# Will this change to a Trainium2 kernel pass its check?

The kernel runs 3 model parts in a row (whispe, codegen350, persimmon) on the 8 cores of one Trainium2 chip. It is written with Tile and Bass and kept as a source tree under src/, which a build step joins into one file. The check builds it, runs it in the instruction-level simulator with the race detector on, and compares the outputs with a reference. The source before the change passes.

## The change

~~~diff
--- a/src/common/ffn.py
+++ b/src/common/ffn.py
@@ -14,8 +14,8 @@
         per = 512 // n
         blocks = h.shape[2]
         for first in range(0, self.hid.shape[1], group):
-            ps = k.banks.f32(self.name, self.bank + first // per, group // per)
-            at = [ps[:, i // per, n * (i % per) : n * (i % per + 1)] for i in range(group)]
+            ps = [k.banks.f32(f"{self.name}{i}", self.bank + first // per + i) for i in range(group // per)]
+            at = [ps[i // per][:, 0, n * (i % per) : n * (i % per + 1)] for i in range(group)]
             for kb in range(blocks):
                 if self.before and first == 0:
                     self.before(kb)
@@ -24,8 +24,8 @@
                         at[i], lhsT=self.w[:, kb, PARTS * m : PARTS * (m + 1)], rhs=h[:, :, kb, :],
                         start=kb == 0 and i % per == 0, stop=kb == blocks - 1, skip_group_check=per > 1,
                     )
-                    if kb == blocks - 1:
-                        self.ready.append((m, at[i]))
+                    if kb == blocks - 1 and i % per == per - 1:
+                        self.ready += [(m - d, at[i - d]) for d in reversed(range(per))]
                     yield
     def step(self, count):
         for _ in range(count):
--- a/src/persimmon/plan.py
+++ b/src/persimmon/plan.py
@@ -9,7 +9,7 @@
 WORK = [
     Buffer("p.z", (64, 1024), BF16, "p.norm", "p.norm"),
     Buffer("p.zl", (128, 8, 32), BF16, "p.norm", "p.up"),
-    Buffer("p.row", (1, 1024), F32, "w.out", "w.out"),
+    Buffer("p.row", (1, 1024), F32, "c.qkv", "c.qkv"),
     Buffer("p.part2", (128, 1024), BF16, "w.up", "c.norm"),
     Buffer("p.relu", (128, 2, 256), F32, "p.up", "p.up"),
     Buffer("p.hid", (128, 8, 256), BF16, "p.up", "p.down"),
--- a/src/schedule.py
+++ b/src/schedule.py
@@ -56,7 +56,8 @@
 def behind_tile(k, j):
     if j:
         w_down.send(k, 0 if j == 1 else j, j + 1)
-        p_fold.weights(k, 3 + j)
+    if j < 3:
+        p_fold.weights(k, 2 + j)
 def nothing():
     pass
 def run(k):
@@ -70,7 +71,7 @@
     c_rotary.tables(k)
     w_out.prepare(k)
     fold = p_fold.Fold(k, 6)
-    fold.step(12)
+    fold.step(4)
     w_out.project(k, w.LEAD, 2)
     fold.step(10)
     w_out.measure(k, w.LEAD)
@@ -79,36 +80,35 @@
     w_out.project(k, w.TRAIL, 0)
     fold.step(10)
     w_out.measure(k, w.TRAIL)
-    fold.turn(4)
-    w_up.start(k, w.LEAD, "e.h0", 4, 2).run()
+    w_up.start(k, w.LEAD, "e.h0", 2, 2).run()
     k.take("p.part2")
     fold_weights(k, range(2))
     w_out.send(k, w.TRAIL, 2, "e.h1", "w.hl1")
     w_out.keep(k, w.TRAIL)
     k.stream.run_behind(p_plan.DOWN_LOADS[:2], k["w.arrived0"])
-    fold_weights(k, range(2, 4))
-    w_down.run(k, LEAD, (2, 4, 6, 2), lambda j: behind_tile(k, j))
-    trail = w_up.start(k, w.TRAIL, "e.h1", 0, 4)
-    trail.run()
+    w_down.run(k, LEAD, (0, 2, 4, 0), lambda j: behind_tile(k, j))
+    w_up.start(k, w.TRAIL, "e.h1", 2, 4).run()
     k.nc.scalar.preload_act_table_set(EXP_SET)
     k.take_rows("w.y", w.MINE)
-    w_hand.total(k, w.LEAD, LEAD, 2)
+    w_hand.total(k, w.LEAD, LEAD, 0)
     c_norm.norm(k)
-    w_down.run(k, TRAIL, (4, 6), lambda j: None)
-    c_norm.send(k, 0)
-    fold_weights(k, range(7, 8))
+    w_down.run(k, TRAIL, (2, 4), lambda j: None)
+    c_norm.send(k, 2)
+    fold_weights(k, range(5, 8))
     w_hand.store(k, w.LEAD)
     c_attend.prepare(k)
     k.take_rows("c.y", c.MINE.stop)
-    warm(k, 7, 24)
-    c_qkv.project(k, 4)
+    fold.step(8)
+    warm(k, 5, 14)
+    c_qkv.project(k, 3)
     k.stream.run_behind(p_plan.DOWN_LOADS[2:], k["c.arrived"])
     w_down.send(k, 4, 6, k["c.arrived"])
     w_hand.to_rank0(k, w.LEAD)
     lead, trail = c_up.start(k, c.LEAD, 0), c_up.start(k, c.TRAIL, 2)
     lead.step(4)
-    c_qkv.turns(k, 2, lambda: lead.step(10))
-    c_qkv.values(k, 4)
+    c_qkv.turns(k, 3, lambda: lead.step(10))
+    c_qkv.values(k, 5)
+    fold.turn(5)
     c_attend.maxima(k, 1, lambda: lead.step(4))
     lead.step(32)
     c_attend.weights(k, 1, lambda: trail.step(6))
~~~

## Review

The first look opens src/schedule.py: in which order do the stages touched by the change run, and which bank arguments do they pass before the change?

~~~text
$ cat -n src/schedule.py | sed -n '1,80p'
1	from src.codegen350 import attend as c_attend
2	from src.codegen350 import config as c
3	from src.codegen350 import down as c_down
4	from src.codegen350 import ffn_up as c_up
5	from src.codegen350 import hand_over as c_hand
6	from src.codegen350 import norm_in as c_norm
7	from src.codegen350 import plan as c_plan
8	from src.codegen350 import qkv as c_qkv
9	from src.codegen350 import rotary as c_rotary
10	from src.common import landing
11	from src.common.norms import EXP_SET
12	from src.common.transpose import warm
13	from src.persimmon import down as p_down
14	from src.persimmon import ffn_up as p_up
15	from src.persimmon import finish as p_finish
16	from src.persimmon import fold as p_fold
17	from src.persimmon import norm_in as p_norm
18	from src.persimmon import plan as p_plan
19	from src.whispe import attend as w_attend
20	from src.whispe import config as w
21	from src.whispe import ffn_down as w_down
22	from src.whispe import ffn_up as w_up
23	from src.whispe import hand_over as w_hand
24	from src.whispe import norm_in as w_norm
25	from src.whispe import out_proj as w_out
26	from src.whispe import plan as w_plan
27	from src.whispe import qkv as w_qkv
28	STAGES = (
29	    "start", "w.norm", "w.qkv", "w.values", "w.attend", "w.out", "w.up", "w.down", "w.hand", "c.norm", "w.late", "c.qkv", 
30	    "c.attend", "c.up", "c.down", "w.last", "c.hand", "p.norm", "c.late", "p.up", "p.down", "p.finish", "end",
31	)
32	LEAD, TRAIL = range(4), range(4, 6)
33	C_LEAD, C_TRAIL = range(2, 4), range(2)
34	def shards():
35	    return {**w_plan.SHARDS, **c_plan.SHARDS, **p_plan.SHARDS}
36	def buffers(tables):
37	    weights = [*w_plan.WEIGHTS, *c_plan.WEIGHTS, *p_plan.WEIGHTS]
38	    return [*tables, *landing.BUFFERS, *weights, *w_plan.WORK, *c_plan.WORK, *p_plan.WORK]
39	def load(k):
40	    group = []
41	    w_norm.load(k)
42	    for one in (w_qkv.load, w_out.load, w_hand.load, c_norm.load, c_hand.load, p_finish.load):
43	        one(k, group)
44	    k.nc.scalar.preload_act_table_set(EXP_SET)
45	    k.stream.run(w_plan.LOADS)
46	    k.stream.small(k.nc.sync, group)
47	    k.stream.run(c_plan.LOADS)
48	    for one in (w_up.load, c_up.load, p_up.load):
49	        one(k)
50	    w_attend.prepare(k)
51	    k.take_rows("w.xl", w.MINE)
52	    k.consts.late()
53	def fold_weights(k, blocks):
54	    for fb in blocks:
55	        p_fold.weights(k, fb)
56	def behind_tile(k, j):
57	    if j:
58	        w_down.send(k, 0 if j == 1 else j, j + 1)
59	        p_fold.weights(k, 3 + j)
60	def nothing():
61	    pass
62	def run(k):
63	    w_norm.run(k, w_qkv.Projections(k).step)
64	    k.stream.run(p_plan.UP_LOADS)
65	    k.local_rows(k["w.xl"], k.ins["whispe_x"], w.TILES)
66	    c_rotary.load(k)
67	    p_norm.load(k)
68	    w_attend.run(k)
69	    k.consts.selectors()
70	    c_rotary.tables(k)
71	    w_out.prepare(k)
72	    fold = p_fold.Fold(k, 6)
73	    fold.step(12)
74	    w_out.project(k, w.LEAD, 2)
75	    fold.step(10)
76	    w_out.measure(k, w.LEAD)
77	    w_out.send(k, w.LEAD, 4, "e.h0", "w.hl0")
78	    w_out.keep(k, w.LEAD)
79	    w_out.project(k, w.TRAIL, 0)
80	    fold.step(10)
~~~

The result showed the stage order and that lines 72 to 80 run the fold on bank 6 among projections on banks 2 and 0. This look asks what the rest of run(k) in src/schedule.py calls after line 80, and with which banks.

~~~text
$ cat -n src/schedule.py | sed -n '80,159p'
80	    fold.step(10)
81	    w_out.measure(k, w.TRAIL)
82	    fold.turn(4)
83	    w_up.start(k, w.LEAD, "e.h0", 4, 2).run()
84	    k.take("p.part2")
85	    fold_weights(k, range(2))
86	    w_out.send(k, w.TRAIL, 2, "e.h1", "w.hl1")
87	    w_out.keep(k, w.TRAIL)
88	    k.stream.run_behind(p_plan.DOWN_LOADS[:2], k["w.arrived0"])
89	    fold_weights(k, range(2, 4))
90	    w_down.run(k, LEAD, (2, 4, 6, 2), lambda j: behind_tile(k, j))
91	    trail = w_up.start(k, w.TRAIL, "e.h1", 0, 4)
92	    trail.run()
93	    k.nc.scalar.preload_act_table_set(EXP_SET)
94	    k.take_rows("w.y", w.MINE)
95	    w_hand.total(k, w.LEAD, LEAD, 2)
96	    c_norm.norm(k)
97	    w_down.run(k, TRAIL, (4, 6), lambda j: None)
98	    c_norm.send(k, 0)
99	    fold_weights(k, range(7, 8))
100	    w_hand.store(k, w.LEAD)
101	    c_attend.prepare(k)
102	    k.take_rows("c.y", c.MINE.stop)
103	    warm(k, 7, 24)
104	    c_qkv.project(k, 4)
105	    k.stream.run_behind(p_plan.DOWN_LOADS[2:], k["c.arrived"])
106	    w_down.send(k, 4, 6, k["c.arrived"])
107	    w_hand.to_rank0(k, w.LEAD)
108	    lead, trail = c_up.start(k, c.LEAD, 0), c_up.start(k, c.TRAIL, 2)
109	    lead.step(4)
110	    c_qkv.turns(k, 2, lambda: lead.step(10))
111	    c_qkv.values(k, 4)
112	    c_attend.maxima(k, 1, lambda: lead.step(4))
113	    lead.step(32)
114	    c_attend.weights(k, 1, lambda: trail.step(6))
115	    c_attend.values(k, 1)
116	    trail.step(32)
117	    lead.store()
118	    trail.store()
119	    k.nc.scalar.preload_act_table_set(EXP_SET)
120	    c_attend.maxima(k, 0, nothing)
121	    c_down.run(k, 2, 0)
122	    c_attend.weights(k, 0, nothing)
123	    c_down.run(k, 3, 2)
124	    c_attend.values(k, 0)
125	    w_hand.total(k, w.TRAIL, TRAIL, 0)
126	    w_hand.store(k, w.TRAIL)
127	    c_down.run(k, 0, 4)
128	    w_hand.to_rank0(k, w.TRAIL)
129	    c_hand.total(k, c.LEAD, C_LEAD, 0)
130	    p_norm.norm(k)
131	    c_down.run(k, 1, 2)
132	    p_norm.send(k, 4)
133	    c_hand.store(k, c.LEAD)
134	    c_hand.to_rank0(k, c.LEAD)
135	    p_up.run(k)
136	    c_hand.total(k, c.TRAIL, C_TRAIL, 6)
137	    c_hand.store(k, c.TRAIL)
138	    c_hand.to_rank0(k, c.TRAIL)
139	    w_hand.to_output(k, w.LEAD, LEAD, k["p.arrived"])
140	    w_hand.to_output(k, w.TRAIL, TRAIL, k["p.arrived"])
141	    c_hand.to_output(k, c.LEAD, C_LEAD, k["p.arrived"])
142	    c_hand.to_output(k, c.TRAIL, C_TRAIL)
143	    p_down.run(k)
144	    p_finish.run(k)
~~~

The result showed the stage order from the third fold step to the end of run(k) in src/schedule.py. This look asks how src/persimmon/fold.py places p.row, its PSUM banks and its steps, turn and weights.

~~~text
$ cat -n src/persimmon/fold.py | sed -n '1,80p'
1	from src.common.types import ALU, F32, PARTS
2	BLOCKS, HALVES = 8, 2
3	def block(k, half, fb):
4	    return k[f"p.wup{2 * half + fb // 4}"][:, fb % 4, :]
5	class Fold:
6	    def __init__(self, k, bank):
7	        self.k, self.row = k, k.banks.pair("p_row", bank)
8	        self.products = self._products()
9	    def _products(self):
10	        k, last = self.k, HALVES * BLOCKS - 1
11	        for i in range(last + 1):
12	            half, fb = divmod(i, BLOCKS)
13	            for n, ps in enumerate(self.row):
14	                k.nc.tensor.matmul(
15	                    ps[:1, 0, :], lhsT=k["p.bm"][:, half, fb : fb + 1], rhs=block(k, half, fb)[:, 512 * n : 512 * (n + 1)],
16	                    start=i == 0, stop=i == last,
17	                )
18	                yield
19	    def step(self, count):
20	        for _ in range(count):
21	            next(self.products, None)
22	    def turn(self, bank):
23	        k, nc, row = self.k, self.k.nc, self.k.take("p.row")
24	        for n, ps in enumerate(self.row):
25	            nc.scalar.copy(out=row[:, 512 * n : 512 * (n + 1)], in_=ps[:1, 0, :])
26	        ps = k.banks.f32("p_column", bank)
27	        for m in range(BLOCKS):
28	            nc.tensor.matmul(
29	                ps[:, 0, m : m + 1], lhsT=row[:, PARTS * m : PARTS * (m + 1)], rhs=k.consts.one[:], start=True, stop=True
30	            )
31	        k.live["p.bias"] = k.small.tile([PARTS, BLOCKS], F32, name="p_bias", bufs=1)
32	        nc.vector.tensor_tensor(out=k["p.bias"][:], in0=ps[:, 0, :BLOCKS], in1=k["p.bup"][:], op=ALU.add)
33	def weights(k, fb):
34	    one, two, part = block(k, 0, fb), block(k, 1, fb), k["p.part2"]
35	    gains = [k["p.gm"][:, half, fb : fb + 1] for half in range(HALVES)]
36	    k.nc.vector.tensor_scalar(out=part[:], in0=two, scalar1=gains[1], scalar2=None, op0=ALU.mult)
37	    k.nc.vector.scalar_tensor_tensor(out=one, in0=one, scalar=gains[0], in1=part[:], op0=ALU.mult, op1=ALU.add)
~~~

fold.py lines 10 to 18 yield 32 products; weights at line 37 writes only the half 0 block, and turn opens p.row and a column bank. This look asks where src/persimmon/plan.py puts p.row, the p.wup buffers and the DOWN_LOADS destinations, and in which stages.

~~~text
$ cat -n src/persimmon/plan.py | sed -n '1,70p'
1	from src.common.arena import Buffer
2	from src.common.stream import Load, whole
3	from src.common.types import AXES, BF16, F32
4	SHARDS = {"persimmon_w_up": (None, AXES), "persimmon_b_up": (AXES,), "persimmon_w_down": (AXES, None)}
5	WEIGHTS = [
6	    *(Buffer(f"p.wup{i}", (128, 4, 1024), BF16, "w.qkv", "p.up") for i in range(4)),
7	    *(Buffer(f"p.wdn{i}", (128, 2, 2048), BF16, ("w.up", "c.qkv")[i // 2], "p.down") for i in range(4)),
8	]
9	WORK = [
10	    Buffer("p.z", (64, 1024), BF16, "p.norm", "p.norm"),
11	    Buffer("p.zl", (128, 8, 32), BF16, "p.norm", "p.up"),
12	    Buffer("p.row", (1, 1024), F32, "w.out", "w.out"),
13	    Buffer("p.part2", (128, 1024), BF16, "w.up", "c.norm"),
14	    Buffer("p.relu", (128, 2, 256), F32, "p.up", "p.up"),
15	    Buffer("p.hid", (128, 8, 256), BF16, "p.up", "p.down"),
16	    Buffer("p.part", (128, 2, 2048), BF16, "p.down", "p.finish"),
17	    Buffer("p.y", (64, 2048), BF16, "p.finish", "p.finish"),
18	]
19	def _up(i):
20	    half, first = i // 2, 4 * (i % 2)
21	    def source(ins):
22	        rows = ins["persimmon_w_up"].rearrange("(h p k) n -> h p k n", h=2, k=8)
23	        return rows[half][:, first : first + 4, :]
24	    return Load(f"p.wup{i}", whole, source)
25	def _down(i):
26	    return Load(f"p.wdn{i}", whole, lambda ins: ins["persimmon_w_down"].rearrange("(m p) n -> p m n", p=128)[:, 2 * i : 2 * i + 2, :])
27	UP_LOADS = [_up(i) for i in range(4)]
28	DOWN_LOADS = [_down(i) for i in range(4)]
~~~

The schedule passes bank numbers to the ffn start calls, and the change rewrites the allocation in src/common/ffn.py. This look asks how src/common/ffn.py allocates, fills and drains its PSUM tiles.

~~~text
$ cat -n src/common/ffn.py | sed -n '1,70p'
1	from src.common.types import ALU, PARTS, SLICE
2	def scale_block(k, h, kb, gain, bias):
3	    at = h[:, :, kb, :]
4	    return k.nc.vector.tensor_scalar(
5	        out=at, in0=at, scalar1=gain[:, kb : kb + 1], scalar2=bias[:, kb : kb + 1], op0=ALU.mult, op1=ALU.add
6	    )
7	class Up:
8	    def __init__(self, k, name, h, w, hid, bank, group, emit, before=None):
9	        self.k, self.name, self.h, self.w, self.hid = k, name, h, w, hid
10	        self.bank, self.group, self.emit, self.before = bank, group, emit, before
11	        self.ready, self.products = [], self._products()
12	    def _products(self):
13	        k, h, n, group = self.k, self.h, 8 * self.h.shape[3], self.group
14	        per = 512 // n
15	        blocks = h.shape[2]
16	        for first in range(0, self.hid.shape[1], group):
17	            ps = k.banks.f32(self.name, self.bank + first // per, group // per)
18	            at = [ps[:, i // per, n * (i % per) : n * (i % per + 1)] for i in range(group)]
19	            for kb in range(blocks):
20	                if self.before and first == 0:
21	                    self.before(kb)
22	                for i, m in enumerate(range(first, first + group)):
23	                    k.nc.tensor.matmul(
24	                        at[i], lhsT=self.w[:, kb, PARTS * m : PARTS * (m + 1)], rhs=h[:, :, kb, :],
25	                        start=kb == 0 and i % per == 0, stop=kb == blocks - 1, skip_group_check=per > 1,
26	                    )
27	                    if kb == blocks - 1:
28	                        self.ready.append((m, at[i]))
29	                    yield
30	    def step(self, count):
31	        for _ in range(count):
32	            next(self.products, None)
33	    def store(self):
34	        split = "p (s j t) -> p s j t"
35	        while self.ready:
36	            m, pre = self.ready.pop(0)
37	            self.emit(m, self.hid[:, m, :].rearrange("p (j s t) -> p s j t", s=8, t=SLICE), pre.rearrange(split, s=8, t=SLICE))
38	    def run(self):
39	        for _ in self.products:
40	            self.store()
41	        self.store()
42	def down_tile(k, name, bank, pairs, j, out):
43	    for n in range(out.shape[1] // 512):
44	        ps, at = k.banks.f32(name, bank + n), slice(512 * n, 512 * (n + 1))
45	        for i, (left, right) in enumerate(pairs):
46	            k.nc.tensor.matmul(
47	                ps[:, 0, :], lhsT=left[:, PARTS * j : PARTS * (j + 1)], rhs=right[:, at], start=i == 0, stop=i == len(pairs) - 1
48	            )
49	        if n % 2:
50	            k.nc.scalar.copy(out=out[:, at], in_=ps[:, 0, :])
51	        else:
52	            k.nc.vector.tensor_copy(out=out[:, at], in_=ps[:, 0, :])
~~~

plan.py gives p.row stages w.out before the change and c.qkv after; p.wup lives from w.qkv to p.up, and p.wdn is separate. The position of p.row depends on the buffer placement. This look asks how src/common/arena.py places a Buffer by its stages.

~~~text
$ cat -n src/common/arena.py | sed -n '1,80p'
1	from dataclasses import dataclass
2	from concourse import mybir
3	ALIGN = 64
4	LIMIT = 190 * 1024
5	@dataclass(frozen=True)
6	class Buffer:
7	    name: str
8	    shape: tuple
9	    dtype: object
10	    born: str
11	    dies: str
12	    @property
13	    def size(self):
14	        n = 4 if self.dtype == mybir.dt.float32 else 2
15	        for d in self.shape[1:]:
16	            n *= d
17	        return -(-n // ALIGN) * ALIGN
18	def pack(buffers, stages):
19	    at = {s: i for i, s in enumerate(stages)}
20	    placed, where = [], {}
21	    for b in buffers:
22	        lo, hi = at[b.born], at[b.dies]
23	        assert lo <= hi, f"{b.name} dies before it is born"
24	        busy = sorted((o, o + s) for o, s, l, h in placed if l <= hi and lo <= h)
25	        spot = 0
26	        for start, end in busy:
27	            if start - spot >= b.size:
28	                break
29	            spot = max(spot, end)
30	        assert spot + b.size <= LIMIT, f"{b.name}: no room at {spot} for {b.size} bytes"
31	        assert b.name not in where, f"{b.name} is listed twice"
32	        placed.append((spot, b.size, lo, hi))
33	        where[b.name] = spot
34	    return where
35	class Arena:
36	    def __init__(self, pool, buffers, stages):
37	        self.pool = pool
38	        self.buffers = {b.name: b for b in buffers}
39	        self.where = pack(buffers, stages)
40	    def take(self, name):
41	        b = self.buffers[name]
42	        return self.pool.tile(list(b.shape), b.dtype, offset=self.where[name], name=name.replace(".", "_"))
~~~

arena.py packs by stage overlap. p.row can share bytes with any buffer outside stage c.qkv. This look asks for the c. buffers' sizes and stages.

~~~text
$ cat -n src/codegen350/plan.py | sed -n '1,70p'
1	from src.common.arena import Buffer
2	from src.common.stream import Load, blocked, tall, whole
3	from src.common.types import AXES, BF16
4	SHARDS = {
5	    "codegen350_w_q": (None, AXES), "codegen350_w_k": (None, AXES), "codegen350_w_v": (None, AXES),
6	    "codegen350_w_o": (AXES, None), "codegen350_w_up": (None, AXES), "codegen350_b_up": (AXES,),
7	    "codegen350_w_down": (AXES, None),
8	}
9	WEIGHTS = [
10	    Buffer("c.wq", (128, 8, 128), BF16, "start", "c.qkv"),
11	    Buffer("c.wk", (128, 8, 128), BF16, "start", "c.qkv"),
12	    Buffer("c.wv", (128, 8, 128), BF16, "start", "c.qkv"),
13	    Buffer("c.wo", (128, 1024), BF16, "start", "c.late"),
14	    Buffer("c.wup", (128, 8, 512), BF16, "start", "c.late"),
15	    Buffer("c.wdn", (128, 4, 1024), BF16, "start", "c.late"),
16	    Buffer("c.cos", (128, 512), BF16, "start", "c.qkv"),
17	    Buffer("c.sin", (128, 512), BF16, "start", "c.qkv"),
18	]
19	WORK = [
20	    Buffer("c.angle", (128, 2, 4, 16), BF16, "start", "w.attend"),
21	    Buffer("c.wide", (128, 2, 4, 128), BF16, "w.attend", "w.attend"),
22	    Buffer("c.z", (64, 1024), BF16, "c.norm", "c.norm"),
23	    Buffer("c.hl", (128, 8, 64), BF16, "c.norm", "c.attend"),
24	    Buffer("c.raw", (128, 3, 512), BF16, "c.qkv", "c.qkv"),
25	    Buffer("c.turn", (128, 4, 512), BF16, "c.qkv", "c.qkv"),
26	    Buffer("c.q", (128, 2, 512), BF16, "w.late", "c.late"),
27	    Buffer("c.k", (128, 2, 512), BF16, "w.late", "c.late"),
28	    Buffer("c.v", (128, 2, 4, 128), BF16, "w.late", "c.late"),
29	    Buffer("c.p", (128, 2, 2, 4, 256), BF16, "c.attend", "c.late"),
30	    Buffer("c.mix", (128, 512), BF16, "c.attend", "c.late"),
31	    Buffer("c.hid", (128, 4, 512), BF16, "c.up", "c.late"),
32	    Buffer("c.part", (128, 4, 1024), BF16, "c.down", "c.late"),
33	    Buffer("c.y", (128, 1024), BF16, "w.late", "p.finish"),
34	]
35	LOADS = [
36	    Load("c.wq", whole, blocked("codegen350_w_q")),
37	    Load("c.wk", whole, blocked("codegen350_w_k")),
38	    Load("c.wv", whole, blocked("codegen350_w_v")),
39	    Load("c.wup", whole, blocked("codegen350_w_up")),
40	    Load("c.wo", whole, lambda ins: ins["codegen350_w_o"][:, :]),
41	    Load("c.wdn", whole, tall("codegen350_w_down")),
42	]
~~~

src/schedule.py lines 37 and 38 list the tables and landing buffers, then the weights, then the work buffers, with whispe first among the weights and among the work buffers. This look asks for the w. buffers' sizes, order and stages, which help decide the holes at p.row's new stage c.qkv.

~~~text
$ cat -n src/whispe/plan.py | sed -n '1,70p'
1	from src.common.arena import Buffer
2	from src.common.stream import Load, blocked, tall, whole
3	from src.common.types import AXES, BF16
4	SHARDS = {
5	    "whispe_w_q": (None, AXES), "whispe_w_k": (None, AXES), "whispe_w_v": (None, AXES),
6	    "whispe_b_q": (AXES,), "whispe_b_k": (AXES,), "whispe_b_v": (AXES,),
7	    "whispe_w_up": (None, AXES), "whispe_b_up": (AXES,), "whispe_w_down": (AXES, None),
8	}
9	WEIGHTS = [
10	    Buffer("w.wq", (128, 8, 128), BF16, "start", "w.qkv"),
11	    Buffer("w.wk", (128, 8, 128), BF16, "start", "w.qkv"),
12	    Buffer("w.wv", (128, 8, 128), BF16, "start", "w.values"),
13	    Buffer("w.wo", (128, 8, 1024), BF16, "start", "w.out"),
14	    Buffer("w.wup", (128, 8, 512), BF16, "start", "w.late"),
15	    Buffer("w.wdn", (128, 4, 1024), BF16, "start", "w.late"),
16	]
17	WORK = [
18	    Buffer("w.x", (128, 6, 1024), BF16, "start", "w.norm"),
19	    Buffer("w.xl", (128, 1024), BF16, "start", "w.out"),
20	    Buffer("w.junk", (128, 1024), BF16, "start", "w.norm"),
21	    Buffer("w.h", (128, 8, 768), BF16, "w.norm", "w.values"),
22	    Buffer("w.q", (128, 2, 768), BF16, "start", "w.attend"),
23	    Buffer("w.k", (128, 2, 768), BF16, "start", "w.attend"),
24	    Buffer("w.v", (128, 2, 6, 128), BF16, "start", "w.attend"),
25	    Buffer("w.p", (128, 2, 2, 6, 256), BF16, "w.attend", "w.attend"),
26	    Buffer("w.mix", (128, 768), BF16, "w.attend", "w.out"),
27	    Buffer("w.hi", (128, 1024), BF16, "w.out", "w.last"),
28	    Buffer("w.lo", (128, 1024), BF16, "w.out", "w.last"),
29	    Buffer("w.z", (96, 1024), BF16, "w.out", "w.out"),
30	    Buffer("w.hl0", (128, 8, 64), BF16, "w.out", "w.late"),
31	    Buffer("w.hl1", (128, 8, 32), BF16, "w.out", "w.late"),
32	    Buffer("w.hid", (128, 4, 768), BF16, "w.up", "w.late"),
33	    Buffer("w.part", (128, 6, 1024), BF16, "w.down", "w.late"),
34	    Buffer("w.y", (128, 1024), BF16, "w.hand", "c.late"),
35	]
36	LOADS = [
37	    Load("w.wk", whole, blocked("whispe_w_k")),
38	    Load("w.wq", whole, blocked("whispe_w_q")),
39	    Load("w.wv", whole, blocked("whispe_w_v")),
40	    Load("w.wo", whole, tall("whispe_w_o")),
41	    Load("w.wup", whole, blocked("whispe_w_up")),
42	    Load("w.wdn", whole, tall("whispe_w_down")),
43	]
~~~

The fold row pair now stays on banks 6 and 7 while c_qkv project, turns and values are passed banks 3, 3 and 5. This look asks which banks and buffers src/codegen350/qkv.py takes.

~~~text
$ cat -n src/codegen350/qkv.py | sed -n '1,60p'
1	from src.codegen350.config import TILES
2	from src.codegen350.rotary import turn
3	from src.common.ffn import scale_block
4	from src.common.landing import hidden
5	from src.common.types import PARTS, SLICE
6	def project(k, bank):
7	    nc, h, raw = k.nc, hidden(k, "e.h0", 64), k.take("c.raw")
8	    k.take("c.turn")
9	    ps = [k.banks.f32(f"c_{x}", bank + i) for i, x in enumerate("qkv")]
10	    for kb in range(8):
11	        k.live["c.arrived"] = scale_block(k, h, kb, k["c.ga"], k["c.ba"])
12	        for i, x in enumerate("qkv"):
13	            nc.tensor.matmul(ps[i][:, 0, :], lhsT=k[f"c.w{x}"][:, kb, :], rhs=h[:, :, kb, :], start=kb == 0, stop=kb == 7)
14	    for i, x in enumerate("qkv"):
15	        own = raw[:, i, :].rearrange("p (j s t) -> p s j t", s=8, t=SLICE)
16	        got = ps[i][:, 0, :].rearrange("p (s j t) -> p s j t", s=8, t=SLICE)
17	        if x == "k":
18	            nc.vector.tensor_copy(out=own, in_=got)
19	        else:
20	            nc.scalar.copy(out=own, in_=got)
21	def turns(k, bank, between):
22	    raw, scratch = k["c.raw"], k["c.turn"]
23	    for i, x in enumerate("qk"):
24	        turn(k, raw[:, i, :], (scratch[:, 2 * i, :], scratch[:, 2 * i + 1, :]), k[f"c.{x}"], bank + i)
25	        between()
26	def values(k, bank):
27	    nc, vt, v = k.nc, k.banks.bf16("c_vt", bank, [PARTS, TILES, PARTS]), k["c.v"]
28	    for j in range(TILES):
29	        nc.tensor.transpose(vt[:, j, :], k["c.raw"][:, 2, PARTS * j : PARTS * (j + 1)], k.consts.ident[:])
30	    nc.scalar.copy(out=v[:, 0, :, :64], in_=vt[:, :, :64])
31	    nc.scalar.copy(out=v[:, 1, :, 64:], in_=vt[:, :, 64:])
~~~

c_attend prepare runs before the fold ends and maxima after it. This look asks which banks and which buffers src/codegen350/attend.py takes, and when.

~~~text
$ cat -n src/codegen350/attend.py | sed -n '1,70p'
1	from src.codegen350.config import TOKENS
2	from src.common.attention import CHUNK, Attention
3	from src.common.types import ALU
4	BANKS = {"s": (4, 5), "st": (4, 5), "av": 6, "row": 6}
5	def prepare(k):
6	    for x in "qkv":
7	        k.take(f"c.{x}")
8	    k.live["c.p"] = None
9	    k.live["c.att"] = Attention(k, "c", TOKENS, True, BANKS)
10	    k["c.att"].prepare()
11	def maxima(k, c, fill):
12	    a = k["c.att"]
13	    for name in ("c.p", "c.mix"):
14	        if k.live.get(name) is None:
15	            k.take(name)
16	    a.p = k["c.p"]
17	    for i in (2 * c, 2 * c + 1):
18	        for h in range(2):
19	            a.scores(i, h)
20	        fill()
21	    a.max_row(c)
22	    fill()
23	def weights(k, c, fill):
24	    for pair in range(c + 1):
25	        for h in range(2):
26	            k["c.att"].weights(c, h, pair)
27	            fill()
28	def values(k, c):
29	    def emit(h, mixed, rec):
30	        out = k["c.mix"][64 * h : 64 * h + 64, CHUNK * c : CHUNK * (c + 1)]
31	        k.nc.vector.tensor_tensor(out=out, in0=mixed, in1=rec, op=ALU.mult)
32	    k["c.att"].values(c, emit)
~~~

c.hid is born at c.up but c_up.start runs at line 108, ahead of the new fold.turn, and p.row dies at c.qkv. This look asks where src/codegen350/ffn_up.py takes c.hid, and its group and bank.

~~~text
$ cat -n src/codegen350/ffn_up.py | sed -n '1,50p'
1	from src.codegen350.config import HIDDEN
2	from src.common.ffn import Up
3	from src.common.landing import hidden
4	from src.common.params import tall_columns
5	from src.common.types import ACT
6	def load(k):
7	    tall_columns(k, "c.bup", k.ins["codegen350_b_up"], HIDDEN // 128)
8	def start(k, rows, bank):
9	    if "c.hid" not in k.live:
10	        k.take("c.hid")
11	    def emit(m, out, pre):
12	        k.nc.scalar.activation(out=out, in_=pre, func=ACT.Gelu_apprx_tanh, bias=k["c.bup"][:, m : m + 1])
13	    positions = k["c.hid"][:, :, 8 * rows.start : 8 * rows.stop]
14	    return Up(k, "c_up", hidden(k, "e.h0", 64)[:, :, :, rows], k["c.wup"], positions, bank, 4, emit)
~~~

c_up.start takes c.hid when called. The w_down.run bank tuples of lines 90 and 97 change. This look asks how src/whispe/ffn_down.py uses the tuple, the callback and its buffers.

~~~text
$ cat -n src/whispe/ffn_down.py | sed -n '1,50p'
1	from src.common.ffn import down_tile
2	from src.common.finish import send_partial
3	def run(k, tiles, banks, then):
4	    if "w.part" not in k.live:
5	        k.take("w.part")
6	    pairs = [(k["w.hid"][:, m, :], k["w.wdn"][:, m, :]) for m in range(4)]
7	    for n, j in enumerate(tiles):
8	        down_tile(k, "w_down", banks[n % len(banks)], pairs, j, k["w.part"][:, j, :])
9	        then(j)
10	def send(k, lo, hi, after=None):
11	    part = k["w.part"][:, lo:hi, :].rearrange("p a b -> p (a b)")
12	    send_partial(k, k["e.got"][:, 1024 * lo : 1024 * hi], part, after)
~~~

ffn_down.py sends w.part, and the packing places p.row over bytes of w.part. The rule for tiles with an offset was not read, so how the build orders p.row after w.part stays unread. Does the check confirm that the changed kernel passes?

## Verdict

1. The change splits the Up tiles into single banks, ends the fold after c_qkv.values and renumbers banks.
2. Fold: 4+10+10 products are issued before weights, 8 after. The first 24 cover i=0 to 11; i=12 to 15 read half 1, blocks 4 to 7. weights writes half 0 only (fold.py 34 to 37). Blocks 0,1, then 2,3,4, then 5,6,7 are each folded once.
3. Banks 6 and 7 stay with p_row until turn. In between: w_out 0 to 5, w_up 2 to 5, w_down 0 to 5, w_hand.total 0 and 1, c_norm.send 2 and 3, warm 5, c_qkv 3 to 5, the c_qkv turns 3 and 4, c_vt 5, c_up 0 and 1. Column bank 5 follows c_vt; max_row opens 6 afterwards.
4. ffn.py appends a bank's tiles once its last product is issued, in the same order of m.
5. p.row: counted from the end of the start-to-end buffers, c.turn and c.hid lie at 104448 to 108544, p.row at 108544 to 112640, inside w.part (105984 to 118272). w.part's last send is issued at line 106, before turn. c.hid, taken earlier, is disjoint. c.part is taken later.
6. Weighing most, and open: the ordering of p.row's first write after w.part's sends rests on Tile's rule for offset tiles, which was not read. It likely waits.

Forecast: passes.

## The check

~~~text
tile_stack_whispe_codegen350_persimmon.py: 42 modules, 1300 lines
Relative error of output 0 in the simulator: 3.464e-03
Relative error of output 1 in the simulator: 4.918e-03
Relative error of output 2 in the simulator: 5.756e-03
1 passed
~~~

## What the pass rests on

The check confirmed that the changed kernel passes. The candidate is the stage of p.row in plan.py line 12, which keeps it off c.hid. This look asks which reads in src/codegen350/down.py keep c.hid in use, and what else they need.

~~~text
$ cat -n src/codegen350/down.py | sed -n '1,40p'
1	from src.common.ffn import down_tile
2	from src.common.finish import send_partial
3	def run(k, j, bank):
4	    if "c.part" not in k.live:
5	        k.take("c.part")
6	    out = k["c.part"][:, j, :]
7	    pairs = [(k["c.mix"], k["c.wo"])] + [(k["c.hid"][:, m, :], k["c.wdn"][:, m, :]) for m in range(4)]
8	    down_tile(k, "c_down", bank, pairs, j, out)
9	    send_partial(k, k["e.got"][:, 1024 * j : 1024 * (j + 1)], out)
~~~

The offset rule for tiles was left open before the check. This look asks which lines of the library's stub lib/concourse/tile_rust.pyi speak of waiting for a tile's slot or release.

~~~text
$ grep -rnE 'offset=|waiting for tile slot|last (access|use|reader)|allocat(ed|ion) order' lib/concourse/tile_rust.pyi
(nothing)
~~~

down.py line 7 showed that c_down reads c.hid together with c.mix; the stub grep found no line on the offset rule. The patch restores the old stage of p.row alone. Does the kernel still build when p.row shares bytes with c.hid?

The stage of p.row in plan.py line 12 keeps its bytes off c.hid, which c_up.start takes before fold.turn takes p.row. With stage w.out, pack puts p.row at 105984 to 110080, overlapping c.hid (104448 to 108544). The copy into p.row should then wait for c.hid's release, whose last reads are in c_down. c_down needs c.mix, whose values and max_row need bank 6, which p_row holds until that copy. This should close a cycle of tile slots, so the build should report a deadlock.

~~~diff
--- a/src/persimmon/plan.py
+++ b/src/persimmon/plan.py
@@ -9,7 +9,7 @@
 WORK = [
     Buffer("p.z", (64, 1024), BF16, "p.norm", "p.norm"),
     Buffer("p.zl", (128, 8, 32), BF16, "p.norm", "p.up"),
-    Buffer("p.row", (1, 1024), F32, "c.qkv", "c.qkv"),
+    Buffer("p.row", (1, 1024), F32, "w.out", "w.out"),
     Buffer("p.part2", (128, 1024), BF16, "w.up", "c.norm"),
     Buffer("p.relu", (128, 2, 256), F32, "p.up", "p.up"),
     Buffer("p.hid", (128, 8, 256), BF16, "p.up", "p.down"),
~~~

Deadlock at the build: Tile's scheduler likely reports that p_row's SBUF slot waits for the release of c_hid, before any of the 8 cores runs.

~~~text
tile_stack_whispe_codegen350_persimmon.py: 42 modules, 1300 lines
Relative error of output 0 in the simulator: 3.464e-03
Relative error of output 1 in the simulator: 4.918e-03
Relative error of output 2 in the simulator: 5.756e-03
1 passed
~~~

The build did not fail: sharing bytes with c.hid passes, likely because c.hid is first written at lead.store, after fold.turn. This look asks which line in docs points to the rule of the offset option.

~~~text
$ grep -rnE 'offset=N|placed (on|over|at)|same (bytes|offset)|tile slot|slot.*(deadlock|release)' docs
(library or docs, not printed)
~~~

Does the library's Tile file, lib/concourse/tile.py, describe placement by offset and the wait it makes?

~~~text
$ grep -rnE 'offset.*tile|placed|deadlock' lib/concourse/tile.py
(library or docs, not printed)
~~~

The grep pointed to docs/trainium-docs/programming-models/02-tile.md lines 48 to 62; the grep in tile.py showed no line on offsets. This look asks what those lines say about first writes and releases.

~~~text
$ cat -n docs/trainium-docs/programming-models/02-tile.md | sed -n '44,66p'
(library or docs, not printed)
~~~

02-tile.md lines 48 to 62 say that the first write of an offset tile waits for the last use of tiles written earlier there; c.hid is written after p.row. Does the build fail when p.row lies on c.k, already written?

Stage c.qkv of p.row (plan.py line 12) keeps it off c.k and c.v, written before fold.turn and read long after. With stage c.norm, pack puts p.row at 121344, c.k's place, and on c.v. The copy into p.row (fold.py line 25) must then wait for the last use of c.k, in weights, whose query row comes from max_row. max_row opens bank 6, still held by p_row0 until that copy. The waits form a cycle, so the build should refuse the kernel.

~~~diff
--- a/src/persimmon/plan.py
+++ b/src/persimmon/plan.py
@@ -9,7 +9,7 @@
 WORK = [
     Buffer("p.z", (64, 1024), BF16, "p.norm", "p.norm"),
     Buffer("p.zl", (128, 8, 32), BF16, "p.norm", "p.up"),
-    Buffer("p.row", (1, 1024), F32, "c.qkv", "c.qkv"),
+    Buffer("p.row", (1, 1024), F32, "c.norm", "c.norm"),
     Buffer("p.part2", (128, 1024), BF16, "w.up", "c.norm"),
     Buffer("p.relu", (128, 2, 256), F32, "p.up", "p.up"),
     Buffer("p.hid", (128, 8, 256), BF16, "p.up", "p.down"),
~~~

Likely a deadlock at the build, before the 8 cores run: Tile's scheduler should report p_row waiting for the slot of c_k or c_v, with c_row on bank 6 waiting behind p_row0.

~~~text
tile_stack_whispe_codegen350_persimmon.py: 42 modules, 1300 lines
E   concourse.bass_interp.DeadlockException: Deadlock detected!
E   Tile p_row_1306 (needed by I-1307, InstTensorCopy from src/persimmon/fold.py:25) is waiting for a slot of tag 'offset=154752 bytes=4096 bufs=1 align_bytes=32' of pool 'arena' (bufs=1); live tiles on the bytes of that tag's free slots: c_k_1180, c_v_1181.
E   If tiles on the same bytes must be live at the same time, give one of them other bytes, for example with offset= or a larger ring window.
Core 0 deadlocked waiting for tile slot p_row_1306 (space=SB, bytes=524288, tag=Some("offset=154752 bytes=4096 bufs=1 align_bytes=32_arena_95")) in I-1307
(cores stuck: [0]; every core's waits and its program are in check.log)
1 failed
~~~

## Why

By 02-tile.md, the first write of a tile placed by offset waits for the last use of tiles written earlier on its bytes. Stage c.qkv keeps p.row off c.k and c.v. Stage c.norm put it on both, and Tile's scheduler stopped the build at the copy in fold.py line 25. The message does not name bank 6, so the link that closes the cycle is not isolated; nor are the bank numbers or the split in ffn.py.

The first try slipped in making p.row wait for c.hid: c.hid is first written at lead.store, after fold.turn, and stage w.out passed.

In these runs p.row failed on bytes of tiles already written and still to be read, and held where the others there were past their last use or first written after its turn.

Read before the verdict: src/schedule.py:1-80, src/schedule.py:80-159, src/persimmon/fold.py:1-80, src/persimmon/plan.py:1-70, src/common/ffn.py:1-70, src/common/arena.py:1-80, src/codegen350/plan.py:1-70, src/whispe/plan.py:1-70, src/codegen350/qkv.py:1-60, src/codegen350/attend.py:1-70, src/codegen350/ffn_up.py:1-50, src/whispe/ffn_down.py:1-50.
